# Will this change to a Trainium2 kernel pass its check?

The kernel runs 3 model parts in a row (dino, conformer, roberta) on the 8 cores of one Trainium2 chip. It is written with Tile and Bass and kept as a source tree under src/, which a build step joins into one file. The check builds it, runs it in the instruction-level simulator with the race detector on, and compares the outputs with a reference. The source before the change passes.

## The change

~~~diff
--- a/src/common/rows.py
+++ b/src/common/rows.py
@@ -29,12 +29,12 @@
     def send(self, sem, sent, *pieces, landing=0):
         to = lambda at: lambda rank: at(self.landings[landing], rank)
         self.ex.post(*(Send(0, to(at), src, sem, sent) for at, src in pieces))
-    def landed(self, *arrivals, also=()):
+    def landed(self, *arrivals):
         arrivals = [(sem, part(self.landings[landing]), self.ex.expected(sem, 0)) for sem, landing, part in arrivals]
         for _, rank in arms(self.ex.tc, ENG.Pool):
             if rank == 0:
                 for sem, ap, n in arrivals:
-                    self.ex.arrives(sem, ap, *also, n=n)
+                    self.ex.arrives(sem, ap, n=n)
     def store(self, *parts, landing=0, in_turn=False, queue=ENG.SP):
         tc, group, src = self.ex.tc, f"{self.name}_stores", self.landings[landing]
         engine = {ENG.SP: tc.nc.sync, ENG.Activation: tc.nc.scalar}[queue]
--- a/src/conformer/config.py
+++ b/src/conformer/config.py
@@ -10,7 +10,7 @@
 Q_SCALE = 0.088388348
 COLS = ((0, 512), (512, 384), (896, 128))
 HALO_TILES = ((0, 2), (2, 4), (4, 6), (6, 8))
-OUT_GROUPS = ((0, 512), (512, 512))
+OUT_GROUPS = (((0, 256), (256, 256)), ((512, 512),))
 QUERY_STEPS = ((0,), (1,), (2,), (3, 4), (5, 6, 7))
 def input_shard_spec():
     die = ("core_b", "hbm")
--- a/src/conformer/conv.py
+++ b/src/conformer/conv.py
@@ -61,7 +61,7 @@
     def acc_of(m, n=1):
         bank, at = (0, m) if m < 4 else (1, m - 4) if m < 7 else (2, 0)
         return accs[bank][:, at * P : (at + n) * P]
-    c.last.leave("out", "f2_sent")
+    c.last.leave()
     c.warm(c.psum1("warm_h")[:], 1)
     for q in range(3):
         place_halo(c, q, u, on_act=True)
--- a/src/conformer/layer.py
+++ b/src/conformer/layer.py
@@ -1,10 +1,10 @@
-from src.common.elementwise import centred_multiply, scale, scaled_add
+from src.common.elementwise import scale, scaled_add
 from src.common.names import ACTF, BF16, F32, P
-from src.common.norm import Moments, root_sqrt
+from src.common.norm import Moments, normalize
 from src.common.rows import whole
 from src.common.turn import turn_at_once
 from src.conformer.attention import attention
-from src.conformer.config import D, EPS, NT, OUT_GROUPS, TAPS
+from src.conformer.config import D, NT, OUT_GROUPS, TAPS
 from src.conformer.conv import convolution
 from src.conformer.mlp import Mlp
 from src.conformer.norm import Turn, finish_moments
@@ -47,14 +47,14 @@
     c.issue_to("q", NT // 2 - 1, depth=3)
     chunk.others()
     c.enter("mlp1")
-    c.keep, c.ph = c.at("keep"), c.at("mlp1")
+    c.keep, c.parts, c.ph = c.at("keep"), c.at("parts"), c.at("mlp1")
     c.mlp1 = mlp
     c.pre, c.x = (c.keep.tile([P, D], F32, name=n) for n in ("pre", "x_res"))
     c.diag, c.taps_made = c.at("diag").tile([P, TAPS * NT, P], BF16, name="diag"), 0
     c.issue_to("o", 0, depth=3)
     turn_vectors(c)
     assert c.free.names[0] == "b_f1down"
-    bias = c.keep.tile([P, D], BF16, name="b_f1down", tag="x_hi")
+    bias = c.parts.tile([P, D], BF16, name="b_f1down", tag="x_hi")
     nc.gpsimd.partition_broadcast(bias[:], c.free.rows[0:1, :])
     scale(nc, c.at("const").tile([P, 1], F32, name="scratch")[:], c.const.minus_half[:], 1.0, nc.gpsimd)
     mlp.up_rest()
@@ -67,10 +67,10 @@
     chunk.own(0, 0, 1)
     c.mean, c.rstd = finish_moments(c, moments)
     release()
-def mlp_2(c, ahead):
+def mlp_2(c, ahead, columns):
     nc = c.nc
     c.enter("mlp2")
-    c.ex.leaves("f2_sent", *(t[:] for t in (*c.edges, *c.last.rows().tiles)), stop=True)
+    c.ex.leaves("f2_sent", *(t[:] for t in c.edges), stop=True)
     c.ph = c.at("mlp2")
     mlp, dst = begin_mlp(c, "f2", c.h2, c.part2, c.x, "g_f2", "b_f2", c.ph, c.psum2("f2_up0"))
     scaled_add(nc, c.pre[:], c.bias_sum[:], 0.5, c.x[:])
@@ -83,34 +83,31 @@
     c.warm(c.psum1("warm_t")[:], 2)
     mlp.up_rest()
     c.ex.leaves("f2_sent", mlp.h[0][:], stop=True)
+    c.last.rows().send("rest", "f2_sent")
     mlp.down_others()
     nc.scalar.preload_act_table(ACTF.Sqrt)
     moments = mlp.down_own(c.pre, c.x)
-    final_rows(c, c.x, moments, *spread_output_vectors(c))
-    mlp.sent()
-def spread_output_vectors(c):
-    gain, bias = c.psum2("g_out"), c.psum2("b_out")
-    c.free.spread("g_out", gain)
-    c.free.spread("b_out", bias)
-    return gain, bias
-def final_rows(c, x, moments, gain, bias):
+    store_columns = columns(c.psum1("columns", BF16))
+    mean, rstd = finish_moments(c, moments)
+    store_columns()
+    final_rows(c, c.x, mean, rstd)
+    mlp.sent(*c.last.rows().tiles)
+def final_rows(c, x, mean, rstd):
     nc, (own, theirs) = c.nc, (c.x_next[:, i, :] for i in range(2))
-    mean, var = moments.close()
-    rstd, invert = root_sqrt(nc, c.work, var, c.const.eps[EPS][:])
-    for i, (lo, n) in enumerate(OUT_GROUPS):
-        cols = slice(lo, lo + n)
-        t = c.ph.tile([P, n], F32, name=f"fin{i}", tag="fin", bufs=2)
-        centred_multiply(nc, t[:], x[:, cols], mean, gain[:, cols])
-        if not i:
-            invert()
-        scaled_add(nc, own[:, cols], t[:], rstd, bias[:, cols])
-        c.ex.to_pair(f"next{i}", (theirs[:, cols], own[:, cols]), sent="out_sent")
-    for i, (lo, n) in enumerate(OUT_GROUPS):
-        c.x_there = c.ex.arrives(f"next{i}", theirs[:, lo : lo + n])
-    rows = lambda y, rank: y[rank * P : (rank + 1) * P, :]
-    c.y.send("out", "out_sent", (rows, own))
-def release(c):
-    rows = c.last.rows()
-    c.ex.leaves("out_sent", c.x_next[:], stop=True)
-    c.y.landed(("out", 0, whole), also=[rows.columns(y) for y in rows.k.y.landings])
+    for sem, groups in enumerate(OUT_GROUPS):
+        for lo, n in groups:
+            normalize(nc, own[:, lo : lo + n], x[:, lo : lo + n], mean, rstd)
+        cols = slice(groups[0][0], sum(groups[-1]))
+        c.ex.to_pair(f"next{sem}", (theirs[:, cols], own[:, cols]), sent="next_sent")
+    for sem, groups in enumerate(OUT_GROUPS):
+        c.x_there = c.ex.arrives(f"next{sem}", theirs[:, groups[0][0] : sum(groups[-1])])
+def send_rows(c, rows):
+    at = lambda y, rank: y[rank * P : (rank + 1) * P, :]
+    c.y.send("out", "rows_sent", (at, rows))
+def release(c, rows):
+    c.ex.leaves("next_sent", c.x_next[:], stop=True)
+    c.ex.leaves("rows_sent", rows)
+    c.y.landed(("out", 0, whole))
+    before = c.last.rows()
+    before.k.y.landed(("rest", 0, before.columns))
 
--- a/src/conformer/mlp.py
+++ b/src/conformer/mlp.py
@@ -73,8 +73,8 @@
         line.run(jobs, fill, empty, reader=lambda job: job[2])
         send_parts(c, self.name, ORDER, self.recv, parts)
         self.parts = [t for pair in parts.values() for t in pair]
-    def sent(self):
-        self.c.ex.leaves(f"{self.name}_sent", *(t[:] for t in self.parts), stop=True)
+    def sent(self, *others):
+        self.c.ex.leaves(f"{self.name}_sent", *(t[:] for t in (*self.parts, *others)), stop=True)
     def _own(self, i):
         hid, down = lambda k: self.hid[0][:, k, :], lambda k, cols: self.down(k, cols)
         return self.own.add(i, hid, down, range(QT))
--- a/src/conformer/norm.py
+++ b/src/conformer/norm.py
@@ -19,7 +19,7 @@
         bank = self.c.psum1(f"pt_{self.tag}{k0}", BF16)
         super().turn(bank[:].rearrange("p (a b) -> p a b", b=P), range(k0, k0 + n))
 def split(c, tag):
-    c.x_hi, c.x_lo = (c.keep.tile([P, D], BF16, name=f"x_{part}_{tag}", tag=f"x_{part}") for part in ("hi", "lo"))
+    c.x_hi, c.x_lo = (c.parts.tile([P, D], BF16, name=f"x_{part}_{tag}", tag=f"x_{part}") for part in ("hi", "lo"))
     copy(c.nc, c.x_hi[:], c.x[:], on_act=True)
     return lambda: subtract(c.nc, c.x_lo[:], c.x[:], c.x_hi[:])
 class ResidualSums(Sums):
--- a/src/conformer/params.py
+++ b/src/conformer/params.py
@@ -11,7 +11,7 @@
     ),
     (("b_f1up", QT), ("g_f2", 8), ("b_f2", 8), ("b_f2up", QT), ("taps", TAPS * NT)),
 )
-ALONG_FREE = ("b_f1down", "b_o", "b_pw2", "b_f2down", "g_out", "b_out")
+ALONG_FREE = ("b_f1down", "b_o", "b_pw2", "b_f2down")
 def row_source(name, ap):
     if name == "taps":
         return [ap[:, :].rearrange("j (m p) -> (j m) p", p=P)]
--- a/src/conformer/plan.py
+++ b/src/conformer/plan.py
@@ -13,7 +13,8 @@
     "conformer",
     ("recv", 2560, 8192, "dino.down", "attention"),
     ("const", 10752, 3328, "dino.down", "mlp2"),
-    ("keep", 15968, 6 * TILE, "mlp1", "mlp2"),
+    ("keep", 15968, 4 * TILE, "mlp1", "mlp2"),
+    ("parts", 24160, 2 * TILE, "mlp1", "conv"),
     ("f1up", 28256, WEIGHT, "dino.down", "mlp1"),
     ("f1down", 44640, WEIGHT, "dino.down", "mlp1"),
     ("attention", 28256, 32256, "attention", "attention"),
@@ -33,7 +34,7 @@
     ("work", 163936, 5152, "dino.down", "mlp2", 3),
     ("hid0", 169088, TILE, "begin", "mlp1"),
     ("handover.x", 169088, 2 * TILE, "conv", "roberta.first"),
-    ("pick", 173728, 1792, "dino.down", "mlp2"),
+    ("pick", 173728, 1024, "dino.down", "mlp2"),
     ("o", 175936, WEIGHT, "mlp1", "attention"),
     ("diag", 192320, 9 * TILE, "mlp1", "conv"),
 )
@@ -44,7 +45,7 @@
 )
 LATE_BLOCK = Block(
     *_mlp("f2"), *(f"halo{g}" for g in range(len(HALO_TILES))), *(f"next{i}" for i in range(len(OUT_GROUPS))),
-    "out", "out_sent",
+    "next_sent", "rest",
 )
 BANKS = bank_rows(
     "conformer", ("one", 0, 4, "begin", "mlp2", 4), ("up0", 4, 2, "begin", "begin"), ("two", 4, 4, "mlp1", "mlp2", 2)
--- a/src/conformer/traffic.py
+++ b/src/conformer/traffic.py
@@ -19,7 +19,7 @@
         [c.at("const").tile(shape, BF16, name=f"{name}{g}") for g in range(len(HALO_TILES))] for name in ("halo_recv", "edge")
     )
     c.x_next = c.arena.region("handover.x").tile([P, 2, D], BF16, name="x_next")
-    c.ex.open(LATE_BLOCK, *c.halo_recv, c.x_next, *c.y.landings, *landings, *c.h2[1:], *c.part2.values())
+    c.ex.open(LATE_BLOCK, *c.halo_recv, c.x_next, *landings, *c.h2[1:], *c.part2.values())
 def slot(j):
     return (j + 1) % CORES
 def send_queries(c, src):
--- a/src/dino/down.py
+++ b/src/dino/down.py
@@ -125,8 +125,7 @@
             self.down.fill(self.tiles[2 + i], half)
     def finish(self, i):
         return self.down.finish(self.tiles[2 + i])
-    def leave(self, sem, sent):
+    def leave(self):
         for tile in self.tiles[2:4]:
             self.down.leave(tile)
-        self.k.out_rows[1].send(sem, sent)
 
--- a/src/main.py
+++ b/src/main.py
@@ -28,6 +28,7 @@
         dino = Layer(program, "dino", outs[0])
         conformer = conformer_plan.Conformer(program, "conformer", outs[1])
         roberta = roberta_plan.Roberta(program, "roberta", outs[2])
+        roberta.ins |= {"g_in": conformer.ins["g_out"], "b_in": conformer.ins["b_out"]}
         dino.feed(dino_plan.loads(dino))
         conformer.feed(conformer_plan.loads(conformer))
         roberta.feed(roberta_plan.loads(roberta))
@@ -45,11 +46,15 @@
             )
             conformer_stages.attention(conformer)
             conformer_stages.convolution(conformer)
-            conformer_stages.mlp_2(conformer, ahead=lambda after: roberta_stages.prefetch(roberta, after))
-        roberta_stages.begin(roberta, conformer.x_next, conformer.x_there)
+            conformer_stages.mlp_2(
+                conformer, ahead=lambda after: roberta_stages.prefetch(roberta, after),
+                columns=lambda bank: roberta.params.turn(bank),
+            )
+        roberta_stages.begin(roberta, conformer.x_next, conformer.x_there, conformer.y.landings)
         with tc.manual_schedule():
             roberta_stages.layers(
-                roberta, beside=lambda: conformer_stages.release(conformer),
+                roberta, send_input=lambda rows: conformer_stages.send_rows(conformer, rows),
+                beside=lambda rows: conformer_stages.release(conformer, rows),
                 stores=lambda: (dino.y.store_halves(), conformer.y.store_halves()),
             )
         roberta_stages.finish(roberta)
--- a/src/roberta/layer.py
+++ b/src/roberta/layer.py
@@ -3,7 +3,7 @@
 from src.roberta.config import D, H, KD, NL, T, VP
 from src.roberta.norm import finish_a, finish_b
 from src.roberta.params import Params
-from src.roberta.start import start
+from src.roberta.start import selector, start
 from src.roberta.steps import ATTENTION, FIRST, LayerSteps
 from src.roberta.traffic import finish, open_block
 def _ffn(k, steps, layer):
@@ -37,15 +37,15 @@
     steps("sqrt dnB0 dnB1 dnB2 dnB3 fuB0 dnB20 dnB21 dnB22 dnB23 fuB2 fzB0")
     steps("dnB30 dnB31 dnB32 dnB33 fuB3 fcB0 faB2 faB3 fgB@a")
     finish_b(k, steps.norm(1, 1))
-def layers(k, beside, stores):
+def layers(k, send_input, beside, stores):
     k.nc.vector.memset(k.scratch[:], 0.0)
-    steps = None
+    k.send_input, steps = send_input, None
     for layer in range(NL):
         steps = LayerSteps(k, layer, steps)
         if layer == 0:
             start(k)
             steps(FIRST)
-            beside()
+            beside(k.out_rows[:])
         else:
             if layer == 1:
                 k.enter("rest")
@@ -61,8 +61,9 @@
 def prefetch(k, after):
     k.params = Params(k)
     k.params.load(k.nc.gpsimd)
+    selector(k)
     k.burst_to("w_v", 0, 0, depth=2, after=after)
-def begin(k, x_in, there):
+def begin(k, x_in, there, landings):
     k.enter("first")
     k.x_in = x_in
     k.stream.hold(there)
@@ -72,5 +73,5 @@
     k.negm_tiles = [k.at("negm").tile([P, P], BF16, name=f"negm{i}") for i in range(4)]
     for X in range(2):
         k.u[0, X] = k.u[1, X] = k.at("u").tile([P, D], BF16, name=f"u{X}")
-    open_block(k)
+    open_block(k, landings)
 
--- a/src/roberta/params.py
+++ b/src/roberta/params.py
@@ -1,15 +1,17 @@
 from src.common.columns import BroadcastRows, Columns
 from src.common.names import ALU, BF16, P
+from src.common.turn import copy
 from src.roberta.config import D, DL, KD, KF, NL, feat
 from src.roberta.plan import RING
 NORMS = ("g_a", "b_a", "g_m", "b_m")
+INPUT = ("g_in", "b_in")
 class Params:
     def __init__(self, k):
         self.k, self.rows = k, {}
         per_layer = lambda names: [(name, NL) for name in names]
         self.qkv = Columns(k, per_layer(("b_q", "b_k", "b_v")), "qkv", [slice(P * c, P * (c + 1)) for c in range(4)], DL)
         ktiles = [feat(site, kk) for site in range(2) for kk in range(KD)]
-        self.norms = Columns(k, per_layer(NORMS), "norms", ktiles, D)
+        self.norms = Columns(k, [*per_layer(NORMS), *((name, 1) for name in INPUT)], "norms", ktiles, D)
         self.up = Columns(k, [("b_up", NL * KF)], "up")
         for block in (self.norms, self.qkv, self.up):
             block.make(k.at("vectors"))
@@ -17,28 +19,43 @@
         region, first = RING[i]
         return self.k.arena.region(region).tile(shape, BF16, name=name, at=first + at)
     def load(self, eng):
-        ins, whole = self.k.ins, lambda name, ap: [ap[:, :]]
+        ins, whole = self.k.ins, lambda name, ap: [ap[:].unsqueeze(0) if name in INPUT else ap[:, :]]
         self.qkv.load(self._slab(1, self.qkv.rows_shape(), "qkv_rows"), eng, source=whole)
         self.raw = BroadcastRows(self.k, self._slab(0, [P, 4, D], "raw"))
         self.raw.load(0, 3, ins["b_o"][0:1, :])
         self.norms.load(self._slab(1, self.norms.rows_shape(), "norm_rows", 1024), eng, source=whole)
         for p, name in ((0, "b_a"), (32, "b_m"), (64, "g_a"), (96, "g_m")):
             self.raw.load(p, 0, ins[name][:, :])
+        for p, name in zip((64, 96), INPUT):
+            self.raw.load(p, 3, ins[name][:].unsqueeze(0))
         in_chunks = lambda name, ap: [ap[:, :].rearrange("l (c m) -> (l c) m", m=P)]
         self.up.load(self._slab(1, self.up.rows_shape(), "up_rows", 3072), eng, source=in_chunks)
     def add_raw_rows(self):
+        self.raw.load(0, 3, self.k.ins["b_in"][:].unsqueeze(0), ALU.add)
         self.raw.load(0, 0, self.k.ins["b_down"][:, :], ALU.add)
         self.raw.load(32, 0, self.k.ins["b_o"][1:NL, :], ALU.add)
+    def broadcast_input_rows(self):
+        tile = lambda i, name: self.k.at("rows").tile([P, D], BF16, name=name, at=i * 2 * D)
+        self.in_gain, self.in_bias, self.in_shift = (tile(i, name) for i, name in ((5, "in_gain"), (6, "in_bias"), (7, "in_shift")))
+        for t, p in ((self.in_gain, 64), (self.in_bias, 96), (self.in_shift, 0)):
+            self.raw.broadcast(t[:], p, 3)
     def broadcast_rows(self, site, layer):
-        for what, p in (("g", (64, 96)[site]), ("s", (0, 32)[site])):
-            t = self.k.at("rows").tile([P, D], BF16, name=f"row_{what}{site}{layer}")
+        for i, (what, p) in enumerate((("g", (64, 96)[site]), ("s", (0, 32)[site]))):
+            at = (4 * layer + 2 * site + i) * 2 * D
+            t = self.k.at("rows").tile([P, D], BF16, name=f"row_{what}{site}{layer}", at=at)
             self.raw.broadcast(t[:], p, layer)
             self.rows.setdefault((site, layer), []).append(t)
-    def turn(self, *blocks):
+    def turn(self, bank):
+        at, blocks = 0, (self.norms, self.qkv, self.up)
         for block in blocks:
-            bank = self.k.bank([P, len(block.slices) * block.pitch], BF16)
-            block.turn_and_store(bank)
-            self.k.release(bank)
+            block.turn(bank[:, at:])
+            at += len(block.slices) * block.pitch
+        def store():
+            for block in blocks:
+                copy(self.k.nc, block.cols[:], block.turned, on_act=True)
+        return store
+    def of_input(self, kk):
+        return [self.norms(name, s=KD + kk) for name in INPUT]
     def gain(self, site, layer, kk):
         return self.norms(NORMS[2 * site], layer, s=KD * site + kk)
     def shift(self, site, layer, kk):
--- a/src/roberta/plan.py
+++ b/src/roberta/plan.py
@@ -16,7 +16,7 @@
     ("res", 12032, 6144, "first", "rest", 3),
     ("small", 18176, 4416, "first", "rest", 2),
     ("prob", 22592, 4096, "first", "rest", 2),
-    ("sel", 26688, 1024, "first", "rest"),
+    ("sel", 26688, 1024, "conformer.mlp2", "rest"),
     ("negm", 173184, 1024, "first", "rest"),
     ("rows", 61024, 12 * 2048, "first", "rest"),
     ("acts", 85600, 12288, "first", "rest"),
@@ -31,7 +31,7 @@
 DONES = [(half, ch) for half in range(2) for ch in range(2)] + [(1, 3)]
 ROWS = [(0, 0), (1, 4), (1, 5)]
 ROW_SEMS = [("rows", X, ch, text) for X, ch in ROWS for text in (range(TEXTS) if ch == LAST_PART else (None,))]
-BLOCK = Block(*ARRIVALS, *DONES, *ROW_SEMS, "rows_sent")
+BLOCK = Block(*ARRIVALS, *DONES, *ROW_SEMS, "rows_sent", "out")
 RING = [(f"roberta.slabs{j}", i * SLAB) for j, n in enumerate((4, 6, 4)) for i in range(n)]
 USES = {"w_k": 64, "w_q": 64, "w_v": 16, "w_o": 16, "w_up": 64, "w_down": 16}
 class Roberta(Layer):
--- a/src/roberta/start.py
+++ b/src/roberta/start.py
@@ -1,9 +1,9 @@
 import concourse.bass as bass
-from src.common.elementwise import add
+from src.common.elementwise import add, multiply
 from src.common.names import BF16, P
-from src.common.turn import copy, repeat
-from src.roberta.config import DH, VP, feat, half
-def _selector(k):
+from src.common.turn import repeat, scale_shift
+from src.roberta.config import D, DH, VP, feat, half
+def selector(k):
     k.sel = k.at("sel").tile([P, 4, P], BF16, name="sel")
     for par in range(2):
         rows = slice(64 * par, 64 * (par + 1))
@@ -11,29 +11,32 @@
 def start(k):
     nc, params = k.nc, k.params
     k.burst(22)
-    k.bo_row = k.at("z").tile([P, k.x_in.shape[2]], BF16, name="bo_row", tag="z")
-    params.raw.broadcast(k.bo_row[:], 0, 3)
     params.add_raw_rows()
+    params.broadcast_input_rows()
     for t in k.v_tiles:
-        nc.vector.memset(t[:, :, :, DH:VP], 1.0)
+        nc.gpsimd.memset(t[:, :, :, DH:VP], 1.0)
     for t in k.negm_tiles:
-        nc.vector.memset(t[:], 0.0)
-    k.warm_bank(8)
-def input_T(k, X, g):
-    ps = k.x_ps[X, g] = k.bank([P, 4, P], BF16)
-    for j in range(4):
-        k.transpose(ps[:, j, :], k.x_in[:, X, feat(1, 4 * g + j)], k.const.ident[:])
-def input_T_copy(k, X, g, on_act):
-    copy(k.nc, k.x_T[:, 4 * g : 4 * g + 4, half(X)], k.x_ps[X, g][:], on_act)
-    k.release(k.x_ps[X, g])
-def bias_columns(k):
-    _selector(k)
-    k.params.turn(k.params.qkv)
-def norm_columns(k):
-    k.params.turn(k.params.norms, k.params.up)
+        nc.gpsimd.memset(t[:], 0.0)
+    k.warm_bank(2)
+def input_T(k, X, q):
+    ps = k.x_ps[X, q] = k.bank([P, 2, P], BF16)
+    for j in range(2):
+        k.transpose(ps[:, j, :], k.x_in[:, X, feat(1, 2 * q + j)], k.const.ident[:])
+def input_T_read(k, X, q, on_act):
+    for j in range(2):
+        gain, shift = k.params.of_input(2 * q + j)
+        scale_shift(k.nc, k.x_T[:, 2 * q + j, half(X)], k.x_ps[X, q][:, j, :], gain, shift, on_act)
+    k.release(k.x_ps[X, q])
+def input_rows(k, X):
+    index = k.program.index("vector")
+    return k.x_in[:, bass.ds(index.other if X else index.side, 1), :].rearrange("p o d -> p (o d)")
+def rows_times_gain(k, X):
+    k.res[0, X] = k.at("res").tile([P, D], BF16, name="res", tag="res")
+    k.out_rows = k.at("rows").tile([P, D], BF16, name="out_rows", at=8 * 2 * D) if X == 0 else k.out_rows
+    multiply(k.nc, (k.res[0, X] if X else k.out_rows)[:], input_rows(k, X), k.params.in_gain[:])
 def start_residual(k, X):
-    res = k.res[0, X] = k.at("res").tile([P, k.x_in.shape[2]], BF16, name="res", tag="res")
-    index = k.program.index("vector")
-    x = k.x_in[:, bass.ds(index.other if X else index.side, 1), :].rearrange("p o d -> p (o d)")
-    add(k.nc, res[:], x, k.bo_row[:])
+    add(k.nc, k.res[0, X][:], (k.res[0, X] if X else k.out_rows)[:], k.params.in_shift[:])
+def output_rows(k):
+    add(k.nc, k.out_rows[:], k.out_rows[:], k.params.in_bias[:])
+    k.send_input(k.out_rows[:])
 
--- a/src/roberta/steps.py
+++ b/src/roberta/steps.py
@@ -3,7 +3,7 @@
 from src.roberta.attention import Attention
 from src.roberta.ffn import Ffn
 from src.roberta.norm import Norm
-from src.roberta.start import bias_columns, input_T, input_T_copy, norm_columns, start_residual
+from src.roberta.start import input_T, input_T_read, output_rows, rows_times_gain, start_residual
 TABLES = {"exp": ACTF.Exp, "gelu": ACTF.Gelu_apprx_tanh, "sqrt": ACTF.Sqrt}
 class LayerSteps(Steps):
     def __init__(self, k, layer, prev):
@@ -20,8 +20,6 @@
         k, att, ffn, on_act = self.k, self.att, self.ffn, engine == "a"
         if kind in TABLES:
             return k.nc.scalar.preload_act_table(TABLES[kind])
-        if kind in ("columns", "normcolumns"):
-            return (bias_columns if kind == "columns" else norm_columns)(k)
         if kind in ("a", "g", "n", "t", "e", "r", "fa", "fz", "fc", "fg", "fn", "ft", "fe", "fr"):
             site = int(kind[0] == "f")
             owner = self.ffn_side() if site else self
@@ -30,10 +28,12 @@
             "w": lambda: k.burst(n, after=k.last_pe),
             "z": lambda: k.warm_bank(n),
             "T": lambda: input_T(k, X, n),
-            "c": lambda: input_T_copy(k, X, n, on_act),
+            "c": lambda: input_T_read(k, X, n, on_act),
             "k": lambda: att.qk_piece("w_k", X, n),
             "q": lambda: att.qk_piece("w_q", X, n),
+            "rt": lambda: rows_times_gain(k, X),
             "rs": lambda: start_residual(k, X),
+            "ry": lambda: output_rows(k),
             "V": lambda: att.v_mm(X, (2 * n, 2 * n + 1)),
             "Ve": lambda: att.v_evac(X, on_act),
             "K": lambda: att.qk_mm("w_k", X, (n,)),
@@ -72,11 +72,12 @@
             "t": lambda: norm.transpose(n),
         }[kind]()
 FIRST = """
-    TA0 cA0@a kA0 kA1 TA1 cA1 columns kA2 kA3 KeA0@a KeA1 qA0 qA1 TB0 cB0 TB1 cB1@a qA2 qA3 QeA0@a QeA1
+    TA0 cA0@a TA1 cA1 kA0 TA2 cA2@a TA3 cA3 kA1 kA2 kA3 KeA0@a KeA1 qA0 qA1 TB0 cB0@a TB1 cB1 qA2 TB2 cB2@a TB3 cB3 qA3
+    QeA0@a QeA1
     kB0 kB1 kB2 kB3 KeB0@a KeB1 qB0 qB1 qB2 qB3 QeB1@a QeB0@a SA1 MA1 SA0 VA0 VB0 VA1 VB1 VB2 mTA1 MA0 mTA0 mcA0 SB0 MB0
-    STA0 PA0 mcA1@a VB3 VA2 VA3 VeA@a STA1 PA1 SB1 VeB PVA0 DA0 mTB0 mcB0 rsA PVA1 xTA0 xcA0@a STB0 PB0 RA1 DA1
-    xTA1 xcA1 RA0 OA10 OA11 uA1@a OA0 OA1 uA0@a MB1 mTB1 mcB1 PVB0 STB1 PB1 DB0 xTB0 xcB0@a rsB aA1 z2 PVB1 DB1
-    RB1 z1 w14 normcolumns z1 xTB1 xcB1@a OB10 OB11 uB1@a RB0 OB0 OB1 uB0@a gelu aA0 gA nA0 tA0 nA1 tA1 eA4@a tA2 eA0 eA6
+    STA0 PA0 mcA1@a VB3 VA2 VA3 VeA@a STA1 PA1 SB1 VeB PVA0 DA0 mTB0 mcB0 rtA rsA PVA1 xTA0 xcA0@a STB0 PB0 RA1 DA1
+    xTA1 xcA1 RA0 OA10 OA11 uA1@a OA0 OA1 uA0@a MB1 mTB1 mcB1 PVB0 STB1 PB1 DB0 xTB0 xcB0@a rtB rsB aA1 z2 PVB1 DB1
+    RB1 z1 w14 ryA z1 xTB1 xcB1@a OB10 OB11 uB1@a RB0 OB0 OB1 uB0@a gelu aA0 gA nA0 tA0 nA1 tA1 eA4@a tA2 eA0 eA6
     eA1 eA7 eA2 eA3 upA eA5@a yA0 yA1 yA2 geA4 geA5 geA6 geA0 geA1 geA7 yA3 geA12 geA8 geA9 geA2 geA3 geA13
     geA10 geA14 geA15 geA11
 """
--- a/src/roberta/traffic.py
+++ b/src/roberta/traffic.py
@@ -1,9 +1,9 @@
 from src.common.names import BF16, ENG, P
 from src.roberta.config import D, LAST_PART, TEXTS, col
 from src.roberta.plan import BLOCK, ROWS
-def open_block(k):
+def open_block(k, landings):
     k.recv = [k.at("recv").tile([P, D], BF16, name=f"recv{i}") for i in range(4)]
-    k.ex.open(BLOCK, *k.recv, *k.y.landings)
+    k.ex.open(BLOCK, *k.recv, *k.y.landings, *landings)
 def keys(site, half, ch):
     key = 1 if ch == 2 else ch
     return (site, half, key), (half, key)
~~~

## Review

The change moves conformer tiles, semaphores and the output-row sends. This read asks where src/conformer/plan.py places each region, with its size, its span of phases and its semaphore block.

~~~text
$ cat -n src/conformer/plan.py | sed -n '1,75p'
1	import concourse.bass as bass
2	from src.common.arena import bank_rows, rows
3	from src.common.exchange import Block
4	from src.common.names import CORES, F32, P
5	from src.common.program import Layer
6	from src.common.stream import Load, k_tiles
7	from src.conformer.config import D, HALO_TILES, NT, OUT_GROUPS, QUERY_STEPS
8	from src.dino.plan import LAST_SEMS
9	TILE = 2 * D
10	WEIGHT = NT * TILE
11	STAGES = ("conformer.begin", "conformer.mlp1", "conformer.attention", "conformer.conv", "conformer.mlp2")
12	REGIONS = rows(
13	    "conformer",
14	    ("recv", 2560, 8192, "dino.down", "attention"),
15	    ("const", 10752, 3328, "dino.down", "mlp2"),
16	    ("keep", 15968, 6 * TILE, "mlp1", "mlp2"),
17	    ("f1up", 28256, WEIGHT, "dino.down", "mlp1"),
18	    ("f1down", 44640, WEIGHT, "dino.down", "mlp1"),
19	    ("attention", 28256, 32256, "attention", "attention"),
20	    ("f2up", 28256, WEIGHT, "conv", "mlp2"),
21	    ("f2down", 44640, WEIGHT, "conv", "mlp2"),
22	    ("vectors", 61024, 4096, "dino.down", "mlp2"),
23	    ("part", 65120, 3 * TILE, "dino.down", "mlp2"),
24	    ("mlp1", 93920, 12288, "mlp1", "mlp1"),
25	    ("v", 93920, WEIGHT, "attention", "attention"),
26	    ("conv", 93920, 8320, "conv", "conv"),
27	    ("mlp2", 81248, 18432, "mlp2", "mlp2"),
28	    ("f1h", 106592, 4 * TILE, "dino.down", "mlp1"),
29	    ("f2h", 106592, 4 * TILE, "conv", "mlp2"),
30	    ("pw2", 114784, WEIGHT, "conv", "conv"),
31	    ("k", 131168, WEIGHT, "dino.down", "conv"),
32	    ("q", 147552, WEIGHT, "dino.down", "conv"),
33	    ("work", 163936, 5152, "dino.down", "mlp2", 3),
34	    ("hid0", 169088, TILE, "begin", "mlp1"),
35	    ("handover.x", 169088, 2 * TILE, "conv", "roberta.first"),
36	    ("pick", 173728, 1792, "dino.down", "mlp2"),
37	    ("o", 175936, WEIGHT, "mlp1", "attention"),
38	    ("diag", 192320, 9 * TILE, "mlp1", "conv"),
39	)
40	def _mlp(name):
41	    return [*(f"{name}_{what}" for what in ("h1", "h2", "h3", "p", "p10", "p11", "sent"))]
42	EARLY_BLOCK = Block(
43	    *_mlp("f1"), *(f"q{i}" for i in range(len(QUERY_STEPS))), "k", "v", *(f"mix{s}" for s in range(1, CORES)), *LAST_SEMS
44	)
45	LATE_BLOCK = Block(
46	    *_mlp("f2"), *(f"halo{g}" for g in range(len(HALO_TILES))), *(f"next{i}" for i in range(len(OUT_GROUPS))),
47	    "out", "out_sent",
48	)
49	BANKS = bank_rows(
50	    "conformer", ("one", 0, 4, "begin", "mlp2", 4), ("up0", 4, 2, "begin", "begin"), ("two", 4, 4, "mlp1", "mlp2", 2)
51	)
52	class Conformer(Layer):
53	    def psum1(self, name, dtype=F32):
54	        return self.at("one").tile([P, 512 if dtype == F32 else 1024], dtype, name=name, tag="one")
55	    def psum2(self, name):
56	        return self.at("two").tile([P, 1024], F32, name=name, tag="two")
57	    def w(self, name, k, cols):
58	        return self.weight(name, k // 2)[:, k % 2, cols]
59	    def vec(self, name, i=0, n=1):
60	        return next(block for block in self.columns if name in block.names)(name, i, n)
61	def up_of(w, key):
62	    for k in range(NT):
63	        yield Load((key, k), (f"conformer.{key}", k * TILE), [P, D], [(lambda t: t[:], w[k * P : (k + 1) * P, :])])
64	def loads(c):
65	    w = {name: ap[:, :] for name, ap in c.ins.items() if name.startswith("w_")}
66	    def heads(i):
67	        def piece(s):
68	            def src():
69	                head = (c.program.index("sync").rank + s) % CORES
70	                return w["w_o"][bass.ds(head * P, P), :]
71	            return lambda t: t[:, s % 4, :], src
72	        return Load(("o", i), ("conformer.o", i * WEIGHT // 2), [P, 4, D], [piece(s) for s in range(4 * i, 4 * i + 4)])
73	    def square(key):
74	        for i in range(NT // 2):
75	            yield Load((key, i), (f"conformer.{key}", 2 * i * TILE), [P, 2, D], k_tiles(w[f"w_{key}"], 2, 2 * i, 2))
~~~

The lines show keep at 15968 with six tiles, handover.x at 169088 from conv to roberta.first, and the late block ending in out and out_sent. This read asks which roberta regions, phases, counters and slabs lie over the moved bytes.

~~~text
$ cat -n src/roberta/plan.py | sed -n '1,75p'
1	from src.common.arena import Banks, bank_rows, rows
2	from src.common.exchange import Block
3	from src.common.names import P
4	from src.common.program import Layer
5	from src.common.stream import Load, k_tiles
6	from src.roberta.config import D, DL, F, KD, LAST_PART, NL, TEXTS
7	SLAB = 8192
8	STAGES = ("roberta.first", "roberta.rest")
9	REGIONS = rows(
10	    "roberta",
11	    ("slabs0", 175936, 4 * SLAB, "conformer.mlp2", "rest"),
12	    ("slabs1", 114784, 6 * SLAB, "conformer.mlp2", "rest"),
13	    ("slabs2", 28256, 4 * SLAB, "first", "rest"),
14	    ("vectors", 2560, 1280, "conformer.mlp2", "rest"),
15	    ("xT", 3840, 8192, "first", "rest"),
16	    ("res", 12032, 6144, "first", "rest", 3),
17	    ("small", 18176, 4416, "first", "rest", 2),
18	    ("prob", 22592, 4096, "first", "rest", 2),
19	    ("sel", 26688, 1024, "first", "rest"),
20	    ("negm", 173184, 1024, "first", "rest"),
21	    ("rows", 61024, 12 * 2048, "first", "rest"),
22	    ("acts", 85600, 12288, "first", "rest"),
23	    ("recv", 97888, 8192, "first", "rest"),
24	    ("zn", 106080, 4096, "first", "rest", 2),
25	    ("z", 110176, 4096, "first", "rest", 2),
26	    ("v", 163936, 4224, "first", "rest"),
27	    ("u", 208704, 4096, "first", "rest"),
28	)
29	BANKS = bank_rows("roberta", ("any", 0, 8, "first", "rest"))
30	ARRIVALS = [(site, half, ch) for site in range(2) for half in range(2) for ch in range(2)] + [(1, 1, 3)]
31	DONES = [(half, ch) for half in range(2) for ch in range(2)] + [(1, 3)]
32	ROWS = [(0, 0), (1, 4), (1, 5)]
33	ROW_SEMS = [("rows", X, ch, text) for X, ch in ROWS for text in (range(TEXTS) if ch == LAST_PART else (None,))]
34	BLOCK = Block(*ARRIVALS, *DONES, *ROW_SEMS, "rows_sent")
35	RING = [(f"roberta.slabs{j}", i * SLAB) for j, n in enumerate((4, 6, 4)) for i in range(n)]
36	USES = {"w_k": 64, "w_q": 64, "w_v": 16, "w_o": 16, "w_up": 64, "w_down": 16}
37	class Roberta(Layer):
38	    def __init__(self, *args):
39	        super().__init__(*args, landings=len(ROWS))
40	        self.u, self.res, self.fin, self.x_ps = {}, {}, {}, {}
41	        self.banks = Banks(self.at("any"))
42	        self.bank, self.release = self.banks.take, self.banks.release
43	        self.last_pe = None
44	    def mm(self, out, lhsT, rhs, start, stop, **kwargs):
45	        self.last_pe = self.nc.tensor.matmul(out, lhsT=lhsT, rhs=rhs, start=start, stop=stop, **kwargs)
46	        return self.last_pe
47	    def transpose(self, out, in_, identity):
48	        self.last_pe = self.nc.tensor.transpose(out, in_, identity)
49	        return self.last_pe
50	    def warm_bank(self, n):
51	        ps = self.bank([P, 512])
52	        self.last_pe = self.warm(ps[:], n)
53	        self.release(ps)
54	    def burst(self, quarters, **how):
55	        self.stream.go(self.stream.amount(quarters), **how)
56	    def qkv(self, layer, name, kk, cols):
57	        return self.weight(name, layer, 0, piece=kk // 2)[:, kk, cols]
58	    def o(self, layer, kk, cols):
59	        return self.weight("w_o", layer, 0, piece=kk)[:, kk, cols]
60	    def up(self, layer, kk, c):
61	        return self.weight("w_up", layer, kk // 2, piece=kk % 2)[:, kk % 2, P * c : P * (c + 1)]
62	    def down(self, layer, kk, cols):
63	        return self.weight("w_down", layer, kk // 4, piece=kk % 4)[:, kk % 4, cols]
64	def pieces_of(k, layer, name, s):
65	    src = k.ins[name][layer, :, :]
66	    if name in ("w_o", "w_up", "w_down"):
67	        n = {"w_o": 4, "w_up": 2, "w_down": 4}[name]
68	        return k_tiles(src, 1, n * s, n)
69	    view = src.rearrange("(q p j) n -> q p (j n)", q=4, p=P)
70	    part = lambda t, q: t[:, 2 * q : 2 * q + 2, :].rearrange("p j n -> p (j n)")
71	    return [(lambda t, q=q: part(t, q), view[q, :, :]) for q in range(4)]
72	def loads(k):
73	    turn = 2
74	    for layer in range(NL):
75	        for name, slabs in (("w_k", 1), ("w_q", 1), ("w_v", 1), ("w_o", 1), ("w_up", 4), ("w_down", 4)):
~~~

The conformer plan alone does not show how a send names its counters. This read asks how src/common/exchange.py opens blocks, posts, counts and waits.

~~~text
$ cat -n src/common/exchange.py | sed -n '1,80p'
1	import contextlib
2	from collections import Counter, defaultdict
3	from dataclasses import dataclass
4	import concourse.bass as bass
5	from src.common.cores import ALL_ENGINES, arms, route, route_to_pair
6	from src.common.names import CORES, ENG, GROUPS
7	class Block:
8	    def __init__(self, *sems):
9	        self.sems = [*sems]
10	        assert len(set(sems)) == len(sems), "two semaphores of one name"
11	def ring_length(blocks):
12	    return max(len(a.sems) + len(b.sems) for a, b in zip(blocks, blocks[1:]))
13	PAIR = "pair"
14	@dataclass
15	class Send:
16	    to: object
17	    dst: object
18	    src: object
19	    sem: object
20	    sent: object = None
21	    mask: int | None = ALL_ENGINES
22	class Exchange:
23	    def __init__(self, tc, stack, blocks):
24	        self.tc, self.stack, self.cc, self.sems = tc, stack.enter_context(contextlib.ExitStack()), None, {}
25	        self.coming, self.going = defaultdict(Counter), defaultdict(Counter)
26	        self.blocks, self.ring = [*blocks], ring_length(blocks)
27	    def open(self, block, *shared):
28	        assert block is self.blocks.pop(0), "blocks open in the order of the plan"
29	        self.stack.close()
30	        late = {sem: self.sems[sem] for sem in (*self.coming, *self.going)}
31	        shared = [t if isinstance(t, bass.AP) else t[:] for t in shared]
32	        n = len(block.sems) if self.cc else self.ring
33	        opened = self.tc.collective(replica_groups=GROUPS, shared_outs=shared, sems=n, alternate_barrier_sems=True)
34	        self.cc = self.stack.enter_context(opened)
35	        self.sems = late | dict(zip(block.sems, self.cc.sems))
36	        assert len(self.sems) == len(late) + len(block.sems), "a name is still in use"
37	    def close(self):
38	        self.stack.close()
39	        assert not (self.coming or self.going), f"never awaited: {[*self.coming, *self.going]}"
40	    def post(self, *sends):
41	        for arm, rank in arms(self.tc, ENG.Pool):
42	            for send in sends:
43	                self._send(arm, rank, send)
44	    def _send(self, arm, rank, send):
45	        to, dst, src, sem = (each(rank) if callable(each) else each for each in (send.to, send.dst, send.src, send.sem))
46	        pid, rid, mask = route_to_pair(arm) if to is PAIR else route(arm, to, send.mask)
47	        done = {} if send.sent is None else {"local_sem": self.sems[send.sent]}
48	        self.cc.remote_dma(
49	            dst, src, remote_sem=self.sems[sem], pid=pid, routing_id=rid, dma_engine_mask=mask, **done
50	        )
51	        if arm.logical < CORES:
52	            self.coming[sem][rank ^ 1 if to is PAIR else to] += bin(mask).count("1")
53	            if send.sent is not None:
54	                self.going[send.sent][rank] += bin(mask).count("1")
55	    def expected(self, sem, rank=None):
56	        counts = self.coming.pop(sem)
57	        assert rank is not None or len({counts[r] for r in range(CORES)}) == 1, f"{sem}: {counts}"
58	        return counts[rank or 0]
59	    def arrives(self, sem, *dsts, n=None):
60	        return self.cc.wait_inc(self.sems[sem], n or self.expected(sem), acquire=list(dsts))
61	    def leaves(self, sent, *srcs, stop=False):
62	        counts = self.going.pop(sent)
63	        def wait(n):
64	            self.cc.wait_inc(self.sems[sent], n, acquire_for_writing=list(srcs), block_collective=stop)
65	        if len({counts[r] for r in range(CORES)}) == 1:
66	            return wait(counts[0])
67	        for _, rank in arms(self.tc, ENG.Pool):
68	            if counts[rank]:
69	                wait(counts[rank])
70	    def to_pair(self, sem, *copies, sent=None):
71	        by_side = lambda ap: (lambda rank: ap(rank % 2)) if callable(ap) else ap
72	        self.post(*(Send(PAIR, by_side(dst), by_side(src), sem, sent) for dst, src in copies))
73	    def swap(self, sem, *copies):
74	        self.to_pair(sem, *copies)
75	        self.arrives(sem, *(dst for dst, _ in copies))
76	    def all_to_all(self, sem, dst, src, pattern="R p (S t) -> S p R t"):
77	        inc = self.cc.remote_dma_broadcast_einops(dst, src, remote_sem=self.sems[sem], rearrange=pattern)
78	        return self.arrives(sem, dst, n=inc)
~~~

Roberta's sel at 26688 begins in mlp2 inside the old keep bytes, and exchange.py carries counters with open counts into the next block. Slots 5 to 8 of the roberta rows region get two users each in the change. Open hazards are roberta rows slots 5 to 8 and parts against sel. This read asks how src/common/arena.py places overlapping tiles.

~~~text
$ cat -n src/common/arena.py | sed -n '1,80p'
1	from dataclasses import dataclass, replace
2	from math import prod
3	from src.common.names import BANK, F32
4	@dataclass(frozen=True)
5	class Row:
6	    region: str
7	    first: int
8	    size: int
9	    since: str
10	    until: str
11	    bufs: int = 1
12	    psum: bool = False
13	def rows(layer, *table):
14	    full = lambda name: name if "." in name else f"{layer}.{name}"
15	    return tuple(Row(full(region), first, size, full(a), full(b), *bufs) for region, first, size, a, b, *bufs in table)
16	def bank_rows(layer, *table):
17	    table = [(region, first * BANK, size * BANK, *rest) for region, first, size, *rest in table]
18	    return tuple(replace(row, psum=True) for row in rows(layer, *table))
19	def bytes_of(shape, dtype):
20	    size = prod(shape[1:]) * (4 if "32" in str(dtype) else 2)
21	    return -(-size // 32) * 32
22	class Region:
23	    def __init__(self, arena, row):
24	        self.arena, self.row = arena, row
25	        self.used, self.slots, self.turns = 0, {}, {}
26	    def tile(self, shape, dtype, name, bufs=None, tag=None, at=None):
27	        self.arena.check_stage(self.row)
28	        size = bytes_of(shape, dtype)
29	        tag, bufs, room = tag or name, bufs or self.row.bufs, max(size, BANK) if self.row.psum else size
30	        if at is not None or tag not in self.slots:
31	            first = self.used if at is None else at
32	            self.slots[tag] = (self.row.first + first, room, bufs)
33	            self.used = max(self.used, first + room * bufs)
34	        offset, room, bufs = self.slots[tag]
35	        assert self.used <= self.row.size, f"{self.row.region}: {self.used} of {self.row.size} bytes used at {name}"
36	        assert size <= room, f"{self.row.region}: {name} is larger than its slot"
37	        if self.row.psum:
38	            turns = {} if bufs == 1 else {"tag": f"{self.row.region}.{tag}", "bufs": bufs}
39	            return self.arena.psum.tile(shape, dtype, name=name, offset=offset, **turns)
40	        n = self.turns[tag] = self.turns.get(tag, -1) + 1
41	        return self.arena.sbuf.tile(shape, dtype, name=name, offset=offset + n % bufs * room)
42	class Arena:
43	    def __init__(self, tc, stack, stages, plan):
44	        self.stages, self.now, self.regions = stages, 0, {}
45	        self.rows = {row.region: row for row in plan}
46	        assert len(self.rows) == len(plan), "two regions of one name"
47	        self.check_plan([row for row in plan if not row.psum], tc.nc.sbuf_bytes_remaining - 32)
48	        self.check_plan([row for row in plan if row.psum], 8 * BANK)
49	        self.sbuf = stack.enter_context(tc.sbuf_pool(name="arena", bufs=1))
50	        self.psum = stack.enter_context(tc.psum_pool(name="banks", bufs=1))
51	    def span(self, row):
52	        return self.stages.index(row.since), self.stages.index(row.until)
53	    def check_plan(self, table, room):
54	        table.sort(key=lambda row: row.first)
55	        for i, row in enumerate(table):
56	            a, b = self.span(row)
57	            assert row.first % 32 == 0 and row.first + row.size <= room, f"{row.region} does not fit"
58	            assert a <= b, row.region
59	            for other in table[i + 1 :]:
60	                a2, b2 = self.span(other)
61	                meet = other.first < row.first + row.size and a2 <= b and a <= b2
62	                assert not meet, f"{row.region} and {other.region} meet at byte {other.first}"
63	    def enter(self, stage):
64	        assert self.stages.index(stage) >= self.now, stage
65	        self.now = self.stages.index(stage)
66	    def check_stage(self, row):
67	        a, b = self.span(row)
68	        assert a <= self.now <= b, f"{row.region} is asked for a tile in {self.stages[self.now]}"
69	    def region(self, name):
70	        if name not in self.regions:
71	            self.regions[name] = Region(self, self.rows[name])
72	        return self.regions[name]
73	class Banks:
74	    def __init__(self, region):
75	        self.region = region
76	        self.free = list(range(8))
77	        self.held = {}
78	    def take(self, shape, dtype=F32, n=1):
79	        starts = [b for b in self.free if n == 1 or (b % 2 == 0 and b + 1 in self.free)]
80	        first = min(starts, key=lambda b: max(self.free.index(b + i) for i in range(n)))
~~~

The order of mlp2 on the engines is still open. This read asks how src/conformer/layer.py runs mlp_2 and release before the change, and where ahead is called.

~~~text
$ cat -n src/conformer/layer.py | sed -n '36,115p'
36	    open_early(c, chunk.shared())
37	    c.mean, c.rstd = finish_moments(c, moments)
38	    chunk.second(0)
39	    up0 = c.at("up0").tile([P, 1024], F32, name="f1_up0")
40	    mlp, dst = begin_mlp(c, "f1", c.h1, c.part1, x, "g_f1", "b_f1", c.at("hid0"), up0)
41	    shared = share_tokens(c, "f1", mlp.h)
42	    chunk.second(1)
43	    chunk.send()
44	    nc.scalar.preload_act_table(ACTF.Silu)
45	    mlp.silu(0, dst)
46	    c.stream.hold(shared[-1])
47	    c.issue_to("q", NT // 2 - 1, depth=3)
48	    chunk.others()
49	    c.enter("mlp1")
50	    c.keep, c.ph = c.at("keep"), c.at("mlp1")
51	    c.mlp1 = mlp
52	    c.pre, c.x = (c.keep.tile([P, D], F32, name=n) for n in ("pre", "x_res"))
53	    c.diag, c.taps_made = c.at("diag").tile([P, TAPS * NT, P], BF16, name="diag"), 0
54	    c.issue_to("o", 0, depth=3)
55	    turn_vectors(c)
56	    assert c.free.names[0] == "b_f1down"
57	    bias = c.keep.tile([P, D], BF16, name="b_f1down", tag="x_hi")
58	    nc.gpsimd.partition_broadcast(bias[:], c.free.rows[0:1, :])
59	    scale(nc, c.at("const").tile([P, 1], F32, name="scratch")[:], c.const.minus_half[:], 1.0, nc.gpsimd)
60	    mlp.up_rest()
61	    c.ex.leaves("f1_sent", mlp.h[0][:], stop=True)
62	    more_taps(c, 28)
63	    scaled_add(nc, c.pre[:], bias[:], 0.5, x)
64	    mlp.down_others((lambda: more_taps(c, 12), lambda: more_taps(c, 10, on_act=True)), (c.diag, c.const.ident, c.half_taps))
65	    nc.scalar.preload_act_table(ACTF.Sqrt)
66	    moments = mlp.down_own(c.pre, c.x, hold=True)
67	    chunk.own(0, 0, 1)
68	    c.mean, c.rstd = finish_moments(c, moments)
69	    release()
70	def mlp_2(c, ahead):
71	    nc = c.nc
72	    c.enter("mlp2")
73	    c.ex.leaves("f2_sent", *(t[:] for t in (*c.edges, *c.last.rows().tiles)), stop=True)
74	    c.ph = c.at("mlp2")
75	    mlp, dst = begin_mlp(c, "f2", c.h2, c.part2, c.x, "g_f2", "b_f2", c.ph, c.psum2("f2_up0"))
76	    scaled_add(nc, c.pre[:], c.bias_sum[:], 0.5, c.x[:])
77	    shared = share_tokens(c, "f2", mlp.h)
78	    nc.scalar.preload_act_table(ACTF.Silu)
79	    mlp.silu(0, dst)
80	    c.stream.hold(shared[0])
81	    c.issue_to("f2down", NT // 2 - 1, depth=3)
82	    ahead(shared[-1])
83	    c.warm(c.psum1("warm_t")[:], 2)
84	    mlp.up_rest()
85	    c.ex.leaves("f2_sent", mlp.h[0][:], stop=True)
86	    mlp.down_others()
87	    nc.scalar.preload_act_table(ACTF.Sqrt)
88	    moments = mlp.down_own(c.pre, c.x)
89	    final_rows(c, c.x, moments, *spread_output_vectors(c))
90	    mlp.sent()
91	def spread_output_vectors(c):
92	    gain, bias = c.psum2("g_out"), c.psum2("b_out")
93	    c.free.spread("g_out", gain)
94	    c.free.spread("b_out", bias)
95	    return gain, bias
96	def final_rows(c, x, moments, gain, bias):
97	    nc, (own, theirs) = c.nc, (c.x_next[:, i, :] for i in range(2))
98	    mean, var = moments.close()
99	    rstd, invert = root_sqrt(nc, c.work, var, c.const.eps[EPS][:])
100	    for i, (lo, n) in enumerate(OUT_GROUPS):
101	        cols = slice(lo, lo + n)
102	        t = c.ph.tile([P, n], F32, name=f"fin{i}", tag="fin", bufs=2)
103	        centred_multiply(nc, t[:], x[:, cols], mean, gain[:, cols])
104	        if not i:
105	            invert()
106	        scaled_add(nc, own[:, cols], t[:], rstd, bias[:, cols])
107	        c.ex.to_pair(f"next{i}", (theirs[:, cols], own[:, cols]), sent="out_sent")
108	    for i, (lo, n) in enumerate(OUT_GROUPS):
109	        c.x_there = c.ex.arrives(f"next{i}", theirs[:, lo : lo + n])
110	    rows = lambda y, rank: y[rank * P : (rank + 1) * P, :]
111	    c.y.send("out", "out_sent", (rows, own))
112	def release(c):
113	    rows = c.last.rows()
114	    c.ex.leaves("out_sent", c.x_next[:], stop=True)
115	    c.y.landed(("out", 0, whole), also=[rows.columns(y) for y in rows.k.y.landings])
~~~

In src/conformer/layer.py line 97 slot 0 of x_next is the core's own rows and slot 1 the pair's. An open point is index.side on x_in for the sent rows. This read asks how src/roberta/start.py reads x_in per half.

~~~text
$ cat -n src/roberta/start.py | sed -n '1,40p'
1	import concourse.bass as bass
2	from src.common.elementwise import add
3	from src.common.names import BF16, P
4	from src.common.turn import copy, repeat
5	from src.roberta.config import DH, VP, feat, half
6	def _selector(k):
7	    k.sel = k.at("sel").tile([P, 4, P], BF16, name="sel")
8	    for par in range(2):
9	        rows = slice(64 * par, 64 * (par + 1))
10	        k.nc.vector.tensor_copy(k.sel[rows, :, :], repeat(k.const.ident[rows, 64 * par : 64 * par + 4], P))
11	def start(k):
12	    nc, params = k.nc, k.params
13	    k.burst(22)
14	    k.bo_row = k.at("z").tile([P, k.x_in.shape[2]], BF16, name="bo_row", tag="z")
15	    params.raw.broadcast(k.bo_row[:], 0, 3)
16	    params.add_raw_rows()
17	    for t in k.v_tiles:
18	        nc.vector.memset(t[:, :, :, DH:VP], 1.0)
19	    for t in k.negm_tiles:
20	        nc.vector.memset(t[:], 0.0)
21	    k.warm_bank(8)
22	def input_T(k, X, g):
23	    ps = k.x_ps[X, g] = k.bank([P, 4, P], BF16)
24	    for j in range(4):
25	        k.transpose(ps[:, j, :], k.x_in[:, X, feat(1, 4 * g + j)], k.const.ident[:])
26	def input_T_copy(k, X, g, on_act):
27	    copy(k.nc, k.x_T[:, 4 * g : 4 * g + 4, half(X)], k.x_ps[X, g][:], on_act)
28	    k.release(k.x_ps[X, g])
29	def bias_columns(k):
30	    _selector(k)
31	    k.params.turn(k.params.qkv)
32	def norm_columns(k):
33	    k.params.turn(k.params.norms, k.params.up)
34	def start_residual(k, X):
35	    res = k.res[0, X] = k.at("res").tile([P, k.x_in.shape[2]], BF16, name="res", tag="res")
36	    index = k.program.index("vector")
37	    x = k.x_in[:, bass.ds(index.other if X else index.side, 1), :].rearrange("p o d -> p (o d)")
38	    add(k.nc, res[:], x, k.bo_row[:])
~~~

The roberta order of broadcasts against the vector steps is still open for slots 5 to 8. This read asks how src/roberta/layer.py runs begin, layers, broadcasts, beside and stores.

~~~text
$ cat -n src/roberta/layer.py | sed -n '1,76p'
1	from src.common.elementwise import add
2	from src.common.names import BF16, F32, P
3	from src.roberta.config import D, H, KD, NL, T, VP
4	from src.roberta.norm import finish_a, finish_b
5	from src.roberta.params import Params
6	from src.roberta.start import start
7	from src.roberta.steps import ATTENTION, FIRST, LayerSteps
8	from src.roberta.traffic import finish, open_block
9	def _ffn(k, steps, layer):
10	    ffn = steps.ffn
11	    if layer == 0:
12	        for row in ((0, 0), (1, 0), (0, 1), (1, 1), (0, 2), (1, 2)):
13	            k.params.broadcast_rows(*row)
14	        add(k.nc, k.scratch[:], k.scratch[:], k.scratch[:], k.nc.gpsimd)
15	    steps("rA aB0 aB1 gB nB0 nB1" if layer == 0 else "w14 rA aB0 aB1 gB@p nB0 nB1")
16	    steps("DNA0 DNA1 tB0 eB0 eB1 eB2 eB3 tB1 tB2 eB4 eB5 eB6 eB7 DNA2")
17	    ffn.up(1, range(0, 2))
18	    steps("DNA3 fuA0 fuA1 w12 rB" if layer == 0 else "DNA3 fuA0 fuA1 rB")
19	    ffn.up(1, range(2, 4))
20	    if layer:
21	        steps("w6")
22	    ffn.up_pipeline(1, range(4, 9))
23	    steps("faA0 faA1 fgA@p fnA0 fnA1 frA@p")
24	    ffn.up(1, range(9, 10))
25	    ffn.up_pipeline(1, range(10, 15))
26	    ffn.up(1, range(15, 16))
27	    steps("exp dnB0 dnB1 dnB2 dnB3 fuB0 ftA0 feA0 feA1 feA2 feA3 ftA1 ftA2 feA4@a feA5@a feA6@a feA7@a dnB20 dnB21 dnB22 dnB23 fuB2")
28	    steps("dnB30 dnB31 dnB32 dnB33")
29	def _ffn_last(k, steps):
30	    steps("rA aB0 aB1 gB@p nB0 nB1")
31	    steps("dnA0 dnA1 dnA2 dnA3 fuA0 tB0 eB0 eB1 eB2 eB3 tB1 tB2 eB4 eB5 eB6 eB7")
32	    steps("dnA10 dnA11 dnA12 dnA13 fuA1 rB faA0 faA1 fgA@p")
33	    finish_a(k, steps.norm(1, 0))
34	    steps.ffn.up(1, range(0, 1))
35	    steps.ffn.up_pipeline(1, range(1, 15))
36	    steps.ffn.up(1, range(15, 16))
37	    steps("sqrt dnB0 dnB1 dnB2 dnB3 fuB0 dnB20 dnB21 dnB22 dnB23 fuB2 fzB0")
38	    steps("dnB30 dnB31 dnB32 dnB33 fuB3 fcB0 faB2 faB3 fgB@a")
39	    finish_b(k, steps.norm(1, 1))
40	def layers(k, beside, stores):
41	    k.nc.vector.memset(k.scratch[:], 0.0)
42	    steps = None
43	    for layer in range(NL):
44	        steps = LayerSteps(k, layer, steps)
45	        if layer == 0:
46	            start(k)
47	            steps(FIRST)
48	            beside()
49	        else:
50	            if layer == 1:
51	                k.enter("rest")
52	            k.banks.reorder()
53	            after_B, after_A, warm = ("w18", "w18", "z2") if layer == 1 else ("w16", "w12", "z3")
54	            steps(ATTENTION.format(after_A=after_A, after_B=after_B, warm=warm))
55	        if layer == NL - 1:
56	            stores()
57	        if layer < NL - 1:
58	            _ffn(k, steps, layer)
59	        else:
60	            _ffn_last(k, steps)
61	def prefetch(k, after):
62	    k.params = Params(k)
63	    k.params.load(k.nc.gpsimd)
64	    k.burst_to("w_v", 0, 0, depth=2, after=after)
65	def begin(k, x_in, there):
66	    k.enter("first")
67	    k.x_in = x_in
68	    k.stream.hold(there)
69	    k.scratch = k.at("vectors").tile([P, 1], F32, name="scratch")
70	    k.x_T, k.y_T = (k.at("xT").tile([P, KD, T], BF16, name=n) for n in ("x_T", "y_T"))
71	    k.v_tiles = [k.at("v").tile([P, 2, H, VP], BF16, name=f"v{i}") for i in range(2)]
72	    k.negm_tiles = [k.at("negm").tile([P, P], BF16, name=f"negm{i}") for i in range(4)]
73	    for X in range(2):
74	        k.u[0, X] = k.u[1, X] = k.at("u").tile([P, D], BF16, name=f"u{X}")
75	    open_block(k)
~~~

The lines before show src/roberta/layer.py line 12 broadcasting six pairs of rows after beside. The row slice for the residual uses index.other and index.side, and slot 0 is written as own in line 97 of src/conformer/layer.py; what side holds was not in those lines. This read asks how src/common/program.py defines index.

~~~text
$ cat -n src/common/program.py | sed -n '1,80p'
1	from src.common.arena import Arena
2	from src.common.constants import Constants
3	from src.common.exchange import Exchange
4	from src.common.matmul import warm
5	from src.common.rows import Rows
6	from src.common.stream import Stream
7	class Index:
8	    def __init__(self, engine):
9	        self.rank = engine.partition_id()
10	        self.side = engine.snap(self.rank % 2)
11	        self.other = engine.snap(1 - self.side)
12	class Program:
13	    def __init__(self, tc, ins, outs, stack, stages, plan, blocks):
14	        self.tc, self.nc, self.ins, self.outs = tc, tc.nc, ins, outs
15	        self.arena = Arena(tc, stack, stages, plan)
16	        self.exchange = Exchange(tc, stack, blocks)
17	        self.sems, self.indices = {}, {}
18	        self.stream = Stream(self)
19	    def make_constants(self):
20	        self.const = Constants(self.nc, self.arena.region("shared"))
21	        return self.const
22	    def semaphore(self, name):
23	        if name not in self.sems:
24	            self.sems[name] = self.tc.alloc_semaphore(name)
25	        return self.sems[name]
26	    def index(self, engine):
27	        if engine not in self.indices:
28	            self.indices[engine] = Index(getattr(self.nc, engine))
29	        return self.indices[engine]
30	class Layer:
31	    def __init__(self, program, name, out, landings=1):
32	        self.program, self.name = program, name
33	        self.tc, self.nc, self.arena = program.tc, program.nc, program.arena
34	        self.ex, self.stream = program.exchange, program.stream
35	        self.ins = {k.removeprefix(name + "_"): v for k, v in program.ins.items() if k.startswith(name + "_")}
36	        self.y = Rows(self.ex, name, out, landings)
37	    @property
38	    def const(self):
39	        return self.program.const
40	    def at(self, region):
41	        return self.arena.region(f"{self.name}.{region}")
42	    def enter(self, stage):
43	        self.arena.enter(f"{self.name}.{stage}")
44	    def warm(self, acc, n):
45	        return warm(self.nc, self.const, acc, n)
46	    def feed(self, loads):
47	        loads = [*loads]
48	        for load in loads:
49	            load.key = (self.name, *load.key)
50	        self.stream.feed(loads)
51	    def weight(self, *key, piece=None):
52	        return self.stream.use((self.name, *key), piece)
53	    def left(self, *key):
54	        return self.stream.left((self.name, *key))
55	    def issue_to(self, *key, **how):
56	        self.stream.go_to((self.name, *key), **how)
57	    def burst_to(self, *key, **how):
58	        self.stream.burst_to((self.name, *key), **how)
~~~

program.py sets side to the partition id modulo 2. This grep asks which roberta lines take a dynamic index.

~~~text
$ grep -rnE 'index|bass\.ds|half\(|swap|x_in|side' src/roberta
src/roberta/norm.py:33:            to = lambda kk: dst[:, kk, half(self.X)]
src/roberta/traffic.py:12:    rows = lambda side: slice(64 * (1 - side), 64 * (2 - side)) if last else slice(0, P)
src/roberta/traffic.py:13:    part = lambda t: lambda side: t[rows(side), col(ch)]
src/roberta/traffic.py:29:    k.y.send(sem, "rows_sent", (rows, src), landing=ROWS.index((X, ch)))
src/roberta/config.py:18:def half(X):
src/roberta/layer.py:40:def layers(k, beside, stores):
src/roberta/layer.py:48:            beside()
src/roberta/layer.py:65:def begin(k, x_in, there):
src/roberta/layer.py:67:    k.x_in = x_in
src/roberta/start.py:14:    k.bo_row = k.at("z").tile([P, k.x_in.shape[2]], BF16, name="bo_row", tag="z")
src/roberta/start.py:25:        k.transpose(ps[:, j, :], k.x_in[:, X, feat(1, 4 * g + j)], k.const.ident[:])
src/roberta/start.py:27:    copy(k.nc, k.x_T[:, 4 * g : 4 * g + 4, half(X)], k.x_ps[X, g][:], on_act)
src/roberta/start.py:35:    res = k.res[0, X] = k.at("res").tile([P, k.x_in.shape[2]], BF16, name="res", tag="res")
src/roberta/start.py:36:    index = k.program.index("vector")
src/roberta/start.py:37:    x = k.x_in[:, bass.ds(index.other if X else index.side, 1), :].rearrange("p o d -> p (o d)")
src/roberta/steps.py:17:    def ffn_side(self):
src/roberta/steps.py:27:            owner = self.ffn_side() if site else self
src/roberta/steps.py:61:            "fu": lambda: self.ffn_side().ffn.down_send(X, n),
src/roberta/attention.py:3:from src.common.matmul import Sums, accumulate, side_by_side
src/roberta/attention.py:17:    def index(self, X, on_act):
src/roberta/attention.py:20:        own = self.k.program.index("scalar" if on_act else "vector")
src/roberta/attention.py:21:        return own.other if X else own.side
src/roberta/attention.py:23:        return half(X) if self.layer else bass.ds(self.index(X, on_act) * P, P)
src/roberta/attention.py:28:        x, w = lambda kk: k.x_T[:, kk, half(X)], lambda kk: k.qkv(self.layer, "w_v", kk, slice(0, DL))
src/roberta/attention.py:31:        ps, X = self.ps["v", X], self.index(X, on_act)
src/roberta/attention.py:32:        v = self.v[:, X : X + 1] if self.layer else self.v[:, bass.ds(X, 1)]
src/roberta/attention.py:45:            w, x = lambda kk: self.chunk(name, kk, c), lambda kk: k.x_T[:, kk, half(X)]
src/roberta/attention.py:54:            w, x = lambda kk, c: self.chunk(name, kk, c), lambda kk: k.x_T[:, kk, half(X)]
src/roberta/attention.py:55:            k.last_pe = side_by_side(k.nc, slots, 2, w, x, kk, range(KD))
src/roberta/attention.py:75:                k.mm(s[:, par, pair, :], self.qT[rows, c, half(X)], self.kT[rows, c, :], True, True)
src/roberta/attention.py:102:                    k.mm(st[:, par, pair, kc, :], self.kT[rows, c, half(kc)], self.qT[rows, c, half(X)], False, kc == 1)
src/roberta/ffn.py:2:from src.common.matmul import Sums, accumulate, side_by_side
src/roberta/ffn.py:23:        up, y = lambda kk, c: k.up(self.layer, kk, c), lambda kk: k.y_T[:, kk, half(X)]
src/roberta/ffn.py:25:            k.last_pe = side_by_side(k.nc, slots, 4, up, y, kk, range(KD))
src/roberta/ffn.py:32:        up, y = lambda kk: k.up(self.layer, kk, c), lambda kk: k.y_T[:, kk, half(X)]
src/roberta/ffn.py:42:        return scale_shift(self.k.nc, self.hT[:, c, half(X)], src, None, bias, func=ACTF.Gelu_apprx_tanh)
src/roberta/ffn.py:66:        hidden, w = lambda kk: self.hT[:, kk, half(X)], lambda kk, cols: k.down(self.layer, kk, cols)
~~~

The roberta grep points to src/roberta/attention.py lines 17 to 32, where layer 0 takes a dynamic index for each half. This read asks how index maps each half there.

~~~text
$ cat -n src/roberta/attention.py | sed -n '14,66p'
14	        self.v = k.v_tiles[layer % 2]
15	        self.ps, self.mT, self.pT, self.mix, self.mixT = {}, {}, {}, {}, {}
16	        self.sums = [Sums(k.nc, COLS) for _ in range(2)]
17	    def index(self, X, on_act):
18	        if self.layer:
19	            return X
20	        own = self.k.program.index("scalar" if on_act else "vector")
21	        return own.other if X else own.side
22	    def tokens(self, X, on_act):
23	        return half(X) if self.layer else bass.ds(self.index(X, on_act) * P, P)
24	    def v_mm(self, X, kks=range(KD)):
25	        k = self.k
26	        if kks[0] == 0:
27	            self.ps["v", X] = k.bank([P, DL])
28	        x, w = lambda kk: k.x_T[:, kk, half(X)], lambda kk: k.qkv(self.layer, "w_v", kk, slice(0, DL))
29	        k.last_pe = accumulate(k.nc, self.ps["v", X][:], x, w, kks, first=kks[0] == 0, last=kks[-1] == KD - 1)
30	    def v_evac(self, X, on_act):
31	        ps, X = self.ps["v", X], self.index(X, on_act)
32	        v = self.v[:, X : X + 1] if self.layer else self.v[:, bass.ds(X, 1)]
33	        dst = v[:, :, :, 0:DH].rearrange("p o h e -> p (o h) e")
34	        copy(self.k.nc, dst, ps[:].rearrange("p (h e) -> p h e", h=H), on_act)
35	        self.k.release(ps)
36	    def chunk(self, name, kk, c):
37	        return self.k.qkv(self.layer, name, kk, slice(P * c, P * (c + 1)))
38	    def qk_mm(self, name, X, chunks=range(4)):
39	        k = self.k
40	        for c in chunks:
41	            g, i = divmod(c, 2)
42	            if i == 0:
43	                self.ps[name, X, g] = k.bank([P, 2, P])
44	            ps = self.ps[name, X, g]
45	            w, x = lambda kk: self.chunk(name, kk, c), lambda kk: k.x_T[:, kk, half(X)]
46	            k.last_pe = accumulate(k.nc, ps[:, i, :], w, x, range(KD))
47	    def qk_piece(self, name, X, q):
48	        k = self.k
49	        if q == 0:
50	            for g in range(2):
51	                self.ps[name, X, g] = k.bank([P, 2, P])
52	        slots = [self.ps[name, X, g][:, i, :] for g in range(2) for i in range(2)]
53	        for kk in (2 * q, 2 * q + 1):
54	            w, x = lambda kk, c: self.chunk(name, kk, c), lambda kk: k.x_T[:, kk, half(X)]
55	            k.last_pe = side_by_side(k.nc, slots, 2, w, x, kk, range(KD))
56	    def qk_evac(self, name, X, g, on_act):
57	        k, ps = self.k, self.ps[name, X, g]
58	        dst, bias = (self.qT, "b_q") if name == "w_q" else (self.kT, "b_k")
59	        cs, qkv, tokens = slice(2 * g, 2 * g + 2), k.params.qkv, self.tokens(X, on_act)
60	        if on_act:
61	            for i in range(2):
62	                c = 2 * g + i
63	                scale_shift(k.nc, dst[:, c, tokens], ps[:, i, :], None, qkv(bias, self.layer, s=c), on_act)
64	        else:
65	            both = repeat(qkv.cols[:, cs, qkv.at[bias] + self.layer], P)
66	            add(k.nc, dst[:, cs, tokens], ps[:], both)
~~~

The lines show attention.py storing local half 0 at index.side. Whether mlp2 still reads x_hi or x_lo while sel lies over bytes of the parts region is open. This read asks what src/conformer/norm.py does with the split tiles and with finish_moments.

~~~text
$ cat -n src/conformer/norm.py | sed -n '1,60p'
1	from src.common.elementwise import subtract
2	from src.common.matmul import Sums
3	from src.common.names import ACTF, BF16, P
4	from src.common.norm import Moments
5	from src.common.turn import TurnedRows, copy
6	from src.conformer.config import D, EPS
7	def finish_moments(c, moments, how="act"):
8	    return moments.finish(c, c.work, EPS, how)
9	class Turn(TurnedRows):
10	    def __init__(self, c, tag, x, gain, bias, dst_of, func=ACTF.Identity, stats=None):
11	        self.c, self.tag, self.x_of = c, tag, x if callable(x) else lambda k, n: x[:, k * P : (k + n) * P]
12	        xh = c.work.tile([P, D], BF16, name=f"xh_{tag}", tag="xh", bufs=2)
13	        mean, rstd = stats or (c.mean, c.rstd)
14	        tile_of = lambda k: slice(k * P, (k + 1) * P)
15	        super().__init__(c, xh, mean, rstd, tile_of, dst_of, lambda k: c.vec(gain, k), lambda k: c.vec(bias, k), func)
16	    def norm(self, k, n):
17	        super().norm(slice(k * P, (k + n) * P), self.x_of(k, n))
18	    def turn(self, k0, n):
19	        bank = self.c.psum1(f"pt_{self.tag}{k0}", BF16)
20	        super().turn(bank[:].rearrange("p (a b) -> p a b", b=P), range(k0, k0 + n))
21	def split(c, tag):
22	    c.x_hi, c.x_lo = (c.keep.tile([P, D], BF16, name=f"x_{part}_{tag}", tag=f"x_{part}") for part in ("hi", "lo"))
23	    copy(c.nc, c.x_hi[:], c.x[:], on_act=True)
24	    return lambda: subtract(c.nc, c.x_lo[:], c.x[:], c.x_hi[:])
25	class ResidualSums(Sums):
26	    def __init__(self, c, lhsT_of, w_of, bias, groups, bank_of):
27	        super().__init__(c.nc, groups)
28	        self.c, self.lhsT_of, self.w_of, self.bias, self.bank_of = c, lhsT_of, w_of, bias, bank_of
29	        self.moments = Moments(c.nc, c.work, len(groups))
30	    def begin(self, i):
31	        super().begin(i, self.bank_of(i))
32	        self.add(i, *self.c.free.operands(self.bias))
33	        self.add_rows(i, self.c.const.ident, self.c.x_hi, self.c.x_lo)
34	    def mm(self, i, k, last=False):
35	        return self.add(i, self.lhsT_of, self.w_of, (k,), last)
36	    def count(self, i):
37	        return self.moments.count(self.acc[i], i)
38	    def save(self, *groups):
39	        return [copy(self.c.nc, self.c.x[:, self.cols(i)], self.acc[i], on_act=True) for i in groups]
~~~

The conv steps before mlp2 may reuse bytes or waits of the edges and rows. This read asks what src/conformer/conv.py does around open_late, leave and the split.

~~~text
$ cat -n src/conformer/conv.py | sed -n '38,100p'
38	    return copy(c.nc, u[:, lo:hi, P + HALO : P + 2 * HALO], recv[:, 1, :, :], on_act)
39	def depthwise(c, u, lo, hi, acc_of):
40	    for m in range(lo, hi):
41	        accumulate(c.nc, acc_of(m), lambda j: u[:, m, j : j + P], lambda j: c.diag[:, j * NT + m, :], range(TAPS))
42	def convolution(c):
43	    nc = c.nc
44	    c.enter("conv")
45	    open_late(c, c.last.k.y.landings)
46	    c.issue_to("pw2", NT // 2 - 1, depth=3)
47	    c.ph = c.at("conv")
48	    hcT = c.ph.tile([P, NT, P], BF16, name="hcT")
49	    u = c.ph.tile([P, NT, P + 2 * HALO], BF16, name="u")
50	    dst, use = gated_matmuls(c, (0, 1), hcT)
51	    turn_in_blocks(Turn(c, "c", c.x, "g_c", "b_c", lambda k: hcT[:, k, :]), use)
52	    nc.scalar.preload_act_table(ACTF.Silu)
53	    c.last.finish(1)
54	    split_rest = split(c, "c")
55	    gate(c, 0, dst[0:4], u)
56	    gate(c, 1, dst[4:8], u)
57	    for q in (2, 3):
58	        gate(c, q, gated_matmuls(c, (q,), hcT)[0], u)
59	    split_rest()
60	    accs = [c.psum2("cv0"), c.psum1("cv1"), c.psum1("cv2")]
61	    def acc_of(m, n=1):
62	        bank, at = (0, m) if m < 4 else (1, m - 4) if m < 7 else (2, 0)
63	        return accs[bank][:, at * P : (at + n) * P]
64	    c.last.leave("out", "f2_sent")
65	    c.warm(c.psum1("warm_h")[:], 1)
66	    for q in range(3):
67	        place_halo(c, q, u, on_act=True)
68	        depthwise(c, u, 2 * q, 2 * q + 2, acc_of)
69	    c.stream.hold(place_halo(c, 3, u, on_act=False))
70	    c.issue_to("f2down", 0, depth=3)
71	    depthwise(c, u, 6, 8, acc_of)
72	    vT = c.ph.tile([P, NT, P], BF16, name="vT")
73	    both = c.psum2("p_acc0")
74	    bank_of = lambda i: both[:, i * 512 : i * 512 + 512] if i < 2 else c.psum1("p_acc2")
75	    w_of = lambda k, cols: c.w("pw2", k, cols)
76	    back = ResidualSums(c, lambda k: vT[:, k, :], w_of, "b_pw2", COLS, bank_of)
77	    back.begin(0)
78	    back.begin(1)
79	    c.warm(c.psum1("warm_d")[:], 1)
80	    moments = Moments(nc, c.work, 3)
81	    for i, n in enumerate((512, 384, P)):
82	        moments.count(accs[i][:, 0:n])
83	    stats = finish_moments(c, moments, how="pool")
84	    blocks = tuple((n, True) for n in (1, 1, 2, 3, 1))
85	    both_groups = lambda k: (back.mm(0, k, k == 7), back.mm(1, k, k == 7))
86	    turn = Turn(c, "d", acc_of, "g_dw", "b_dw", lambda k: vT[:, k, :], ACTF.Silu, stats)
87	    turn_in_blocks(turn, both_groups, blocks, ahead=2)
88	    nc.scalar.preload_act_table(ACTF.Sqrt)
89	    counted = [back.count(i) for i in (0, 1)]
90	    saved = back.save(0, 1)
91	    for i in (0, 1):
92	        unordered(c.tc, saved[i], counted[1 - i], "two banks of one tile")
93	    back.begin(2)
94	    for k in range(NT):
95	        back.mm(2, k, k == 7)
96	    back.count(2)
97	    c.bias_sum = c.psum2("b_f2down")
98	    c.free.spread("b_f2down", c.bias_sum)
99	    c.warm(c.psum1("warm_p")[:], 5)
100	    c.mean, c.rstd = finish_moments(c, back.moments)
~~~

The last lines show the last reads of x_hi and x_lo at back.begin(2) in conv, ahead of sel in mlp2. Still to be decided: does a core with an odd rank send its pair's rows in place of its own?

## Verdict

1. The change moves the conformer gain and bias into roberta, so x_next holds normalized rows, and output A is sent from out_rows at step ryA.
2. Memory: sel at 26688 lies in parts, which ends in conv; split tiles are last read at conv.py line 93.
3. Rows slots 5 to 8 are reused by the broadcasts of src/roberta/layer.py lines 12 and 13, which come after FIRST and release; release declares the rows_sent wait for out_rows, in slot 8, before that, without stop=True.
4. Counters: rest and next_sent stay open across the block as late names (exchange.py line 30). The h[0] wait pops f2_sent before rest is posted, and Mlp.sent now covers the row tiles. Tile's own slot rules were not read.
5. Deciding hazard: src/conformer/layer.py line 97 puts own rows in slot 0 and the pair's in slot 1. Before, own was sent to rank * P. Now out_rows comes from slot index.side, which is rank modulo 2 (program.py lines 9 and 10). On an odd rank that is slot 1, the pair's rows. This suits the residual, since attention.py lines 20 to 23 store halves in absolute order, but send_rows still writes to rank * P. Odd blocks of the conformer output likely hold even rows: wrong values.

Forecast: wrong values.

## The check

~~~text
tile_stack_dino_conformer_roberta_b.py: 49 modules, 3603 lines
Relative error of output 0 in the simulator: 2.994e-03
Relative error of output 1 in the simulator: 8.698e-01
Relative error of output 2 in the simulator: 7.198e-03
E   AssertionError: relative error 8.698369e-01 > 2e-2 in output 1
E   assert 0.8698368568303982 < 0.02
1 failed
~~~

## Finding the cause

The check gave relative error 8.698e-01 in output 1 and small errors in outputs 0 and 2, so the conformer rows are wrong while roberta's input and residual hold. This read asks how the changed start.py forms and sends out_rows per half.

~~~text
$ cat -n src/roberta/start.py | sed -n '1,45p'
1	import concourse.bass as bass
2	from src.common.elementwise import add, multiply
3	from src.common.names import BF16, P
4	from src.common.turn import repeat, scale_shift
5	from src.roberta.config import D, DH, VP, feat, half
6	def selector(k):
7	    k.sel = k.at("sel").tile([P, 4, P], BF16, name="sel")
8	    for par in range(2):
9	        rows = slice(64 * par, 64 * (par + 1))
10	        k.nc.vector.tensor_copy(k.sel[rows, :, :], repeat(k.const.ident[rows, 64 * par : 64 * par + 4], P))
11	def start(k):
12	    nc, params = k.nc, k.params
13	    k.burst(22)
14	    params.add_raw_rows()
15	    params.broadcast_input_rows()
16	    for t in k.v_tiles:
17	        nc.gpsimd.memset(t[:, :, :, DH:VP], 1.0)
18	    for t in k.negm_tiles:
19	        nc.gpsimd.memset(t[:], 0.0)
20	    k.warm_bank(2)
21	def input_T(k, X, q):
22	    ps = k.x_ps[X, q] = k.bank([P, 2, P], BF16)
23	    for j in range(2):
24	        k.transpose(ps[:, j, :], k.x_in[:, X, feat(1, 2 * q + j)], k.const.ident[:])
25	def input_T_read(k, X, q, on_act):
26	    for j in range(2):
27	        gain, shift = k.params.of_input(2 * q + j)
28	        scale_shift(k.nc, k.x_T[:, 2 * q + j, half(X)], k.x_ps[X, q][:, j, :], gain, shift, on_act)
29	    k.release(k.x_ps[X, q])
30	def input_rows(k, X):
31	    index = k.program.index("vector")
32	    return k.x_in[:, bass.ds(index.other if X else index.side, 1), :].rearrange("p o d -> p (o d)")
33	def rows_times_gain(k, X):
34	    k.res[0, X] = k.at("res").tile([P, D], BF16, name="res", tag="res")
35	    k.out_rows = k.at("rows").tile([P, D], BF16, name="out_rows", at=8 * 2 * D) if X == 0 else k.out_rows
36	    multiply(k.nc, (k.res[0, X] if X else k.out_rows)[:], input_rows(k, X), k.params.in_gain[:])
37	def start_residual(k, X):
38	    add(k.nc, k.res[0, X][:], (k.res[0, X] if X else k.out_rows)[:], k.params.in_shift[:])
39	def output_rows(k):
40	    add(k.nc, k.out_rows[:], k.out_rows[:], k.params.in_bias[:])
41	    k.send_input(k.out_rows[:])
~~~

The helper that start.py multiplies out_rows with is still unread. This read asks what multiply and add in src/common/elementwise.py issue, and on which engine by default.

~~~text
$ cat -n src/common/elementwise.py | sed -n '1,30p'
1	from src.common.names import ALU
2	def _two(nc, out, a, b, op, engine):
3	    return (engine or nc.vector).tensor_tensor(out=out, in0=a, in1=b, op=op)
4	def add(nc, out, a, b, engine=None):
5	    return _two(nc, out, a, b, ALU.add, engine)
6	def subtract(nc, out, a, b, engine=None):
7	    return _two(nc, out, a, b, ALU.subtract, engine)
8	def multiply(nc, out, a, b, engine=None):
9	    return _two(nc, out, a, b, ALU.mult, engine)
10	def scaled_add(nc, out, a, scale, b):
11	    return nc.vector.scalar_tensor_tensor(out=out, in0=a, scalar=scale, in1=b, op0=ALU.mult, op1=ALU.add)
12	def shifted_multiply(nc, out, a, shift, b):
13	    return nc.vector.scalar_tensor_tensor(out=out, in0=a, scalar=shift, in1=b, op0=ALU.add, op1=ALU.mult)
14	def centred_multiply(nc, out, a, mean, b):
15	    return nc.vector.scalar_tensor_tensor(out=out, in0=a, scalar=mean, in1=b, op0=ALU.subtract, op1=ALU.mult)
16	def scale(nc, out, a, factor, engine=None):
17	    return (engine or nc.vector).tensor_scalar(out, a, factor, None, ALU.mult)
~~~

Any use of out_rows outside start.py bears on the patch and is not yet listed for the changed tree. This grep asks for each use of out_rows, input_rows and rows_times_gain in roberta.

~~~text
$ grep -rnE 'out_rows|input_rows|rows_times_gain|send_input' src/roberta
src/roberta/params.py:37:    def broadcast_input_rows(self):
src/roberta/layer.py:40:def layers(k, send_input, beside, stores):
src/roberta/layer.py:42:    k.send_input, steps = send_input, None
src/roberta/layer.py:48:            beside(k.out_rows[:])
src/roberta/start.py:15:    params.broadcast_input_rows()
src/roberta/start.py:30:def input_rows(k, X):
src/roberta/start.py:33:def rows_times_gain(k, X):
src/roberta/start.py:35:    k.out_rows = k.at("rows").tile([P, D], BF16, name="out_rows", at=8 * 2 * D) if X == 0 else k.out_rows
src/roberta/start.py:36:    multiply(k.nc, (k.res[0, X] if X else k.out_rows)[:], input_rows(k, X), k.params.in_gain[:])
src/roberta/start.py:38:    add(k.nc, k.res[0, X][:], (k.res[0, X] if X else k.out_rows)[:], k.params.in_shift[:])
src/roberta/start.py:40:    add(k.nc, k.out_rows[:], k.out_rows[:], k.params.in_bias[:])
src/roberta/start.py:41:    k.send_input(k.out_rows[:])
src/roberta/steps.py:6:from src.roberta.start import input_T, input_T_read, output_rows, rows_times_gain, start_residual
src/roberta/steps.py:34:            "rt": lambda: rows_times_gain(k, X),
~~~

The listing shows out_rows built at line 36 from input_rows(k, 0), which is slot index.side, and sent at line 41 after the bias. This run asks whether forming the sent rows from slot 0, the core's own rows, brings output 1 within the bound.

The message names output 1, the conformer output, at relative error 8.698e-01. In src/roberta/start.py line 36 sets out_rows to slot index.side of x_in times the gain, lines 40 and 41 add the bias and send it. src/conformer/layer.py puts the core's own rows in slot 0 and the pair's in slot 1, and index.side is the rank modulo 2. On an odd rank out_rows is thus the pair's rows, yet send_rows writes them to rank * P, so the odd blocks get the rows of the rank below. The residual needs that order, since layer 0 of attention stores its halves by the same index; the output does not. The new line 36, which shares one product between residual and output, set it off.

~~~diff
--- a/src/roberta/start.py
+++ b/src/roberta/start.py
@@ -37,6 +37,7 @@
 def start_residual(k, X):
     add(k.nc, k.res[0, X][:], (k.res[0, X] if X else k.out_rows)[:], k.params.in_shift[:])
 def output_rows(k):
+    multiply(k.nc, k.out_rows[:], k.x_in[:, 0, :], k.params.in_gain[:])
     add(k.nc, k.out_rows[:], k.out_rows[:], k.params.in_bias[:])
     k.send_input(k.out_rows[:])
 
~~~

The kernel likely builds and passes, with output 1 at an error of a few thousandths and outputs 0 and 2 as before. The residual of half A reads out_rows before the new product overwrites it on the same vector engine, and the cost is one more product of P by D.

~~~text
tile_stack_dino_conformer_roberta_b.py: 49 modules, 3604 lines
Relative error of output 0 in the simulator: 2.994e-03
Relative error of output 1 in the simulator: 5.297e-03
Relative error of output 2 in the simulator: 7.198e-03
1 passed
~~~

## Why

In src/conformer/layer.py, final_rows puts a core's own rows in slot 0 of x_next, and the pair's arrive in slot 1. With the change, rows_times_gain in src/roberta/start.py built out_rows from slot index.side, the rank modulo 2, and send_rows in src/conformer/layer.py sent it to the rows from rank * P. On an odd rank that slot holds the pair's rows. The check failed on output 1 at 8.698e-01, outputs 0 and 2 within the bound. Recomputing out_rows from slot 0 before the bias brought output 1 to 5.297e-03. No run prints an error per block; the odd blocks are inferred from the source. In both passing versions the rows sent to rank * P came from slot 0 while the residual picked its slot by index; sending the slot picked by index failed.

Read before the verdict: src/conformer/plan.py:1-75, src/roberta/plan.py:1-75, src/common/exchange.py:1-80, src/common/arena.py:1-80, src/conformer/layer.py:36-115, src/roberta/start.py:1-40, src/roberta/layer.py:1-76, src/common/program.py:1-80, src/roberta/attention.py:14-66, src/conformer/norm.py:1-60, src/conformer/conv.py:38-100.
